# Will this change to a Trainium2 kernel pass its check?

The kernel runs 3 model parts in a row (falcon, hunyuan, whisper) on the 8 cores of one Trainium2 chip. It is written with Tile and Bass and kept as a source tree under src/, which a build step joins into one file. The check builds it, runs it in the instruction-level simulator with the race detector on, and compares the outputs with a reference. The source before the change passes.

## The change

~~~diff
--- a/src/falcon/down.py
+++ b/src/falcon/down.py
@@ -33,8 +33,14 @@
         pe = lambda: _matmuls(k, s, 0, cut, acc, f0, 4)
         return f"{tag}.0.{lo}.{f0}", mm_us(width, 4), pe, [k.hid_ready[s][f0 // 4], k.ready_down[0][f0 // 4]]
     first, last = k.plan.accumulate(bank, [step(f0) for f0 in range(0, KF, 4)], 50 + s, scope=tag)
-    final = lambda: nc.vector.tensor_tensor(k.own[s][:, cut], acc[:, :width], rest[:, cut], ALU.add)
-    return k.ops(tag)(f"{tag}.final{lo}", {"dve": (0.1 + dve_us(width), final)}, [last, *waits], 5, closes=[first])
+    op, done = k.ops(tag), k.own[s][:, cut]
+    if s < NS - 1:
+        final = lambda: nc.vector.tensor_tensor(done, acc[:, :width], rest[:, cut], ALU.add)
+        return op(f"{tag}.final{lo}", {"dve": (0.1 + dve_us(width), final)}, [last, *waits], 5, closes=[first])
+    add = lambda: nc.vector.tensor_tensor(rest[:, cut], acc[:, :width], rest[:, cut], ALU.add)
+    added = op(f"{tag}.add{lo}", {"dve": (0.1 + dve_us(width), add)}, [last, k.down_base[s]], 5, closes=[first])
+    final = lambda: nc.vector.tensor_copy(done, rest[:, cut])
+    return op(f"{tag}.final{lo}", {"dve": (dve_us(width), final)}, [added, *waits], 5.1)
 def _plan_for_peer(k, s, i, cut, bank, rest, waits):
     nc, tag, lo, width = k.nc, f"down{s}", cut.start, cut.stop - cut.start
     op, name = k.ops(tag), f"{tag}.{i}.{lo}"
@@ -55,7 +61,7 @@
     nc, tag = k.nc, f"down{s}"
     rest = k.at("rest", [P, DC], F32, f"rest{s}", plus=s * 2 * KB)
     add = lambda: nc.vector.tensor_tensor(rest[:], k.x2[s][:], k.b_down[:], ALU.add)
-    base = k.ops(tag)(f"{tag}.base", {"dve": (0.6, add)}, [k.hid_ready[s][0]], 50 + s)
+    k.down_base[s] = base = k.ops(tag)(f"{tag}.base", {"dve": (0.6, add)}, [k.hid_ready[s][0]], 50 + s)
     got, done = {c: base for c in range(0, DC, P)}, []
     for n, (i, lo, width) in enumerate(_down_order(s)):
         bank, cut, blocks = ("acc", "s0", "acc", "s1")[n % 4], slice(lo, lo + width), range(lo, lo + width, P)
--- a/src/falcon/plan.py
+++ b/src/falcon/plan.py
@@ -51,7 +51,7 @@
     tiles = receive()
     k.exchange.open(Block([*k.recv, *k.outbuf, *tiles], 26 + len(tiles)))
     loaded = k.load("guest", *plan_first(), [k.up_read[3][3]], prio=70)
-    k.here, k.stored = {}, {}
+    k.here, k.stored, k.down_base = {}, {}, {}
     for s in range(NS):
         for lo, width, ready in plan_down(k, s):
             plan_gather(k, s, lo, width, ready)
~~~

## Review

The diff splits the last down-projection sum of slice NS-1 into an add into rest and a copy into own, and drops the peer waits from the add. What does src/falcon/down.py hold around those functions, and which readers and writers of rest does it show?

~~~text
$ cat -n src/falcon/down.py | sed -n '1,80p'
1	from concourse import bass
2	from src.common.base import ALU, BF, F32, P
3	from src.common.evacuate import ACT
4	from src.common.exchange import Move
5	from src.common.handover import Rows
6	from src.common.layout import KB
7	from src.common.planner import Later, act_us, dve_us, mm_us
8	from src.common.topology import ALL_ENGINES, FAR_ENGINES, FAR_TWO_HOPS, NEAR_ENGINES, xor_index
9	from src.common.weights import Weight, rows_apart
10	from src.falcon.config import DC, KF, NS
11	def plan_load_w_down(k, i, deps, prio, pace=None):
12	    def cols_of_peer(t, n):
13	        cols = bass.ds(xor_index(k.core.on(k.nc.sync) % 4, i) * DC, DC)
14	        return rows_apart(k.ins["w_down"][t * P : (t + n) * P, cols])
15	    key = ("w_up1", "w_down1", "w_down2", "w_up0")[i]
16	    k.w_down[i] = w = Weight(k, key, cols_of_peer, KF, DC, 4, whole=True, name=f"w_down{i}")
17	    plain = lambda part: lambda: k.stream.plain(w.load(part))
18	    k.ready_down[i] = [k.load(f"w_down{i}.{part}", 0.5, plain(part), deps, prio=prio, pace=pace) for part in range(4)]
19	def _down_order(s):
20	    if s < NS - 1:
21	        return [(i, 0, DC) for i in (1, 2, 3, 0)]
22	    others = lambda lo, n: [(i, lo, n) for i in (1, 2, 3)]
23	    own = [(0, lo, P) for lo in range(0, DC, P)]
24	    return [*others(0, 256), own[0], *others(256, 128), *others(384, 128), *own[1:]]
25	def _matmuls(k, s, i, cut, acc, f0=0, count=KF):
26	    hid = lambda f: k.hid[s][:, f, :]
27	    out = acc.opened()[:, : cut.stop - cut.start]
28	    return k.w_down[i].moving(k.nc, out, hid, cut, range(f0, f0 + count))
29	def _plan_own(k, s, cut, bank, rest, waits):
30	    nc, tag, lo, width = k.nc, f"down{s}", cut.start, cut.stop - cut.start
31	    acc = Later(lambda: k.acc(bank, (P, DC), name="down"))
32	    def step(f0):
33	        pe = lambda: _matmuls(k, s, 0, cut, acc, f0, 4)
34	        return f"{tag}.0.{lo}.{f0}", mm_us(width, 4), pe, [k.hid_ready[s][f0 // 4], k.ready_down[0][f0 // 4]]
35	    first, last = k.plan.accumulate(bank, [step(f0) for f0 in range(0, KF, 4)], 50 + s, scope=tag)
36	    final = lambda: nc.vector.tensor_tensor(k.own[s][:, cut], acc[:, :width], rest[:, cut], ALU.add)
37	    return k.ops(tag)(f"{tag}.final{lo}", {"dve": (0.1 + dve_us(width), final)}, [last, *waits], 5, closes=[first])
38	def _plan_for_peer(k, s, i, cut, bank, rest, waits):
39	    nc, tag, lo, width = k.nc, f"down{s}", cut.start, cut.stop - cut.start
40	    op, name = k.ops(tag), f"{tag}.{i}.{lo}"
41	    acc = Later(lambda: k.acc(bank, (P, DC), name="down"))
42	    part = k.at("part", [P, width], BF, f"part{s}_{i}_{lo}", plus=((3 * s + i - 1) * DC + lo) * 2)
43	    def section():
44	        in_ = acc.open()[:, :width]
45	        reads = [k.hid[s][:], k.w_down[i].chunks[0][0][:]]
46	        k.drain.run(f"down{s}_{i}", reads, [(lambda: _matmuls(k, s, i, cut, acc), acc[:], ACT, part[:], part[:], in_)])
47	    a = op(name, {"pe": (mm_us(width, KF), section)}, [*k.hid_ready[s], *k.ready_down[i]], 50 + s, opens=bank)
48	    b = op(name + ".copy", {"act": (act_us(width), lambda: None)}, [a], 9, closes=[a])
49	    def plan(rank):
50	        return [Move.of(ALL_ENGINES if i == 1 else NEAR_ENGINES, part[:], [(rank ^ i, k.recv[s][:, i - 1, cut])])]
51	    c = k.send(name + ".send", lambda: k.exchange.deliver(plan, "all", [k.recv[s][:, i - 1, cut]]), [b], 8, 3.0)
52	    add = lambda: nc.vector.tensor_tensor(rest[:, cut], rest[:, cut], k.recv[s][:, i - 1, cut], ALU.add)
53	    return op(name + ".add", {"dve": (dve_us(width), add)}, [c, *waits], 50 + s)
54	def plan_down(k, s):
55	    nc, tag = k.nc, f"down{s}"
56	    rest = k.at("rest", [P, DC], F32, f"rest{s}", plus=s * 2 * KB)
57	    add = lambda: nc.vector.tensor_tensor(rest[:], k.x2[s][:], k.b_down[:], ALU.add)
58	    base = k.ops(tag)(f"{tag}.base", {"dve": (0.6, add)}, [k.hid_ready[s][0]], 50 + s)
59	    got, done = {c: base for c in range(0, DC, P)}, []
60	    for n, (i, lo, width) in enumerate(_down_order(s)):
61	        bank, cut, blocks = ("acc", "s0", "acc", "s1")[n % 4], slice(lo, lo + width), range(lo, lo + width, P)
62	        waits = list(dict.fromkeys(got[c] for c in blocks))
63	        if i == 0:
64	            done.append((lo, width, _plan_own(k, s, cut, bank, rest, waits)))
65	        else:
66	            got.update(dict.fromkeys(blocks, _plan_for_peer(k, s, i, cut, bank, rest, waits)))
67	    return done
68	def make_outbuf(k):
69	    k.outbuf = [Rows(k.at("outbuf", [P, 8, DC], BF, f"outbuf{s}", plus=8 * s * KB)) for s in range(NS)]
70	    k.own = [k.at("own", [P, DC], BF, f"own{s}", plus=s * KB) for s in range(NS - 1)] + [k.outbuf[NS - 1][:, 0, :]]
71	    k.nc.vector.memset(k.outbuf[NS - 1][:], 0.0)
72	def plan_gather(k, s, lo, width, ready):
73	    cut = slice(lo, lo + width)
74	    small = width <= P
75	    near, far = (NEAR_ENGINES, FAR_TWO_HOPS) if small else (ALL_ENGINES, FAR_ENGINES)
76	    lanes = [(), ALL_ENGINES, near, near, FAR_ENGINES, FAR_ENGINES, far, far]
77	    def gather():
78	        if s < NS - 1:
79	            k.outbuf[s].share(k.exchange, k.own[s][:], "all")
80	        else:
~~~

Lines 52-53 of src/falcon/down.py show each peer's add rewriting rest in place on the vector engine, chained through waits, while line 58 shows base as its first writer. Hazards to settle: lost order between the new add and the peer adds, earlier closing of the bank, and the order of waits on the vector engine. Line 56 shows rest as a name given to k.at, with a two-kilobyte offset per slice; the memory at that name may be shared with other tensors. Which tensors share bytes with rest, own and outbuf in the falcon map of src/common/layout.py?

~~~text
$ cat -n src/common/layout.py | sed -n '1,80p'
1	KB = 1024
2	END = 207 * KB + 512
3	SHARED = (209920, END)
4	FALCON = dict(
5	    w_up0=0, w_up1=16 * KB,
6	    x_late=0,
7	    h_in=16 * KB,
8	    w_o=32 * KB,
9	    mix_in=48 * KB,
10	    outbuf=32 * KB,
11	    own=76 * KB,
12	    h2=64 * KB,
13	    x2=80 * KB,
14	    mix_src=88 * KB,
15	    x=92 * KB, xn=100 * KB, h=108 * KB, w_qkv=124 * KB, v=148 * KB, ka=153 * KB, qa=161 * KB, pt=169 * KB,
16	    mix=181 * KB, junk=182 * KB,
17	    w_up2=92 * KB, w_up3=108 * KB, w_down1=124 * KB, w_down2=140 * KB, recv=156 * KB, part=168 * KB,
18	    rest=181 * KB,
19	)
20	FALCON_KEPT = [(189 * KB, SHARED[0])]
21	FALCON_BANKS = dict(acc=(0, 1), s0=(2,), s1=(3,), st=(4,), pv=(6, 7))
22	R4 = 0
23	R0 = R4 + 24640
24	R5 = R0 + 32768
25	E1 = R5 + 13824
26	R2 = E1 + 21440
27	R1 = R2 + 34144
28	R3 = R1 + 30976
29	E2 = R3 + 16896
30	E3 = E2 + 23904
31	HUNYUAN = dict(
32	    wmod01=R2, bm01r=R2 + 11264, wqkv=R2 + 16896, bqkvr=R2 + 28512, cond=R2 + 29568, hrows=R2 + 29920,
33	    bqkv=R2 - 1056, hT=R2, zn=R3, wmod2=R3 + 11264,
34	    w_o=R1, w_cq=R0, w_co=R2, qT=R4, kT=R4 + 3072, V=R4 + 6144, pt=R4 + 8288, mix=R4 + 22112,
35	    memx=R5, memT=R5 + 4096, wckv=R5 + 8192,
36	    wmod345=R0, p=R4, cpt=R4 + 4096, mix2=R4 + 7168, mix2T=R4 + 9984, q2=R4 + 12096, x2b=R4 + 13632, csq=R4 + 15744,
37	    qc=R5, cT=R5 + 3072, x2rows=R5 + 5184, rall=R5 + 8000, x2tok=R5 + 11072, cAll=R3,
38	    w_up=R1, part=R1 + 16896, w_down=R0, gate=R0 + 16896, hid=R0 + 22528,
39	    t4=R4, o=R4 + 5632, xb=R4 + 7168, u3=R4 + 17856, recv=R2, outg=R2 + 16896,
40	)
41	EARLY = [(E1, R2 - 1056), (E2, E3)]
42	HUNYUAN_KEPT = [(E3, SHARED[0])]
43	HUNYUAN_BANKS = dict(
44	    condT=(5,), modps=(6, 7, 3), b01ps=(5,), bqkvps=(6,), turnh=(4,), turnv=(6,),
45	    tp=(4, 5, 6, 7), qk=(3, 4), vv=(5, 6), tq=(7,),
46	    se=(0, 1, 2, 3, 4, 5, 0, 1, 2, 0, 1, 5), s=(0, 1), st=(2, 4), row=(7,), pv=(6,),
47	    ttp=(0, 1), kv=(4, 5), tkn=(6,),
48	    xot=(1, 2), mxt=(3,), acc=(0, 1, 2),
49	    cacc=(0, 1), cs=(3, 4, 7, 3, 0, 1, 4, 7), css=(2,), ctp=(5,), cpv=(6,), m2t=(2,), coacc=(0, 1, 7),
50	    mean=(3,), var=(4,), gps=(5, 6, 5), bps=(7,), xps=(6, 7),
51	    up=(0, 1, 2, 3, 4, 5), dn=(0, 1, 2, 3, 4, 0, 1, 2, 3, 4, 0, 1, 2, 3, 4, 0, 1, 0),
52	)
53	WHISPER = dict(memT=R1, w_up=R0, w_down=R2, w_coO=R0 + 22528, w_coC=R0 + 25088)
54	WHISPER_EARLY = [(E1, R2), (E2, E3), (R4 + 9280, R4 + 17856)]
55	WHISPER_BESIDE = [(R3, E2), (R1 + 15360, R1 + 16896), (R5, R5 + 11072), (R4 + 17856, R0), (R0 + 31744, R5),
56	                  (R1 + 25344, R3), (R0 + 16896, R0 + 22528)]
57	WHISPER_BEHIND = [(R1 + 16896, R1 + 25344), (R0 + 26368, R0 + 31744), (R0 + 12800, R0 + 16896), (R4, R4 + 9280),
58	                  (R2 + 12800, R2 + 16896), (R2 + 19712, R1)]
59	WHISPER_KEPT = WHISPER_BESIDE + WHISPER_BEHIND
60	WHISPER_BANKS = dict(
61	    lnA=(5,), hT=(7, 5), b_qkv=(2,), xres=(3,), qk=(6,), v=(7,),
62	    qkT=(5,), qkcT=(7,), s=(6, 5, 7), sPT=(6,), smix=(5,),
63	    memT=(0, 1), kv=(2, 3, 4), kv_late=(6, 7),
64	    x=(5, 6), gram=(7,),
65	    cqrows=(0,), cqgb=(5,), cq=(7,), cqT=(7,), cqcT=(5,),
66	    cs=(0, 3), PT=(0, 3, 1, 4), norm=(0,), co=(2,), coc=(5,),
67	    upgb=(4,), x2t=(7,), up=(0, 1, 2, 3, 4), dn=(7, 5, 0), ln3=(6,), red=(4,),
68	)
69	def _apart(what, spans):
70	    spans = sorted(spans)
71	    for (_, end), (start, _) in zip(spans, spans[1:]):
72	        assert end <= start, (what, end, start)
73	def _of(places, **sizes):
74	    return [(places[key], places[key] + size) for key, size in sizes.items()]
75	def check():
76	    for kept in (FALCON_KEPT, HUNYUAN_KEPT + EARLY, WHISPER_KEPT + WHISPER_EARLY):
77	        _apart("spans of a layer", kept + [SHARED])
78	    down = _of(FALCON, w_up0=32 * KB, outbuf=32 * KB, h2=12 * KB, own=3 * KB, x2=8 * KB, w_down1=32 * KB,
79	               recv=24 * KB, rest=8 * KB)
80	    first = _of(HUNYUAN, wmod01=11264, bm01r=5632, wqkv=11616, bqkvr=1056, cond=352, hrows=192, bqkv=1056)
~~~

Layout lines 7-18 put rest at 181 KB beside mix and junk, outbuf at 32 KB and recv at 156 KB, and line 21 gives acc banks 0 and 1, s0 bank 2, s1 bank 3. The order of the new operations hangs on the planner named in line 7 of src/falcon/down.py. How does src/common/planner.py handle opens, closes, dependencies and order, and which operation does it pick first when priorities differ?

~~~text
$ cat -n src/common/planner.py | sed -n '1,80p'
1	from src.common.ordering import under, wait_for
2	def mm_us(n, count=1):
3	    return count * max(n / 1950.0 + 0.0005, 0.026)
4	def act_us(n, scaled=False):
5	    return (0.27 if scaled else 0.18) + n / 1200.0
6	def dve_us(n, rate=1):
7	    return 0.07 + n / (960.0 * rate)
8	SEM_US = 0.12
9	class Op:
10	    __slots__ = ("name", "ways", "deps", "prio", "opens", "closes", "lag", "end", "seq", "engine", "last", "pace")
11	    def __init__(self, name, ways, deps, prio, opens, closes, lag, seq, pace):
12	        self.name, self.ways, self.prio, self.lag = name, ways, prio, lag
13	        self.opens = (opens,) if isinstance(opens, str) else opens or ()
14	        self.closes = [c if isinstance(c, tuple) else (c, c.opens[0]) for c in closes]
15	        self.deps = [d for d in (*deps, pace) if d is not None]
16	        self.seq, self.end, self.engine, self.last, self.pace = seq, None, None, None, pace
17	class Later:
18	    def __init__(self, make):
19	        self.make, self.tile = make, None
20	    def open(self):
21	        self.tile = self.make()
22	        return self.tile
23	    def opened(self):
24	        return self.open() if self.tile is None else self.tile
25	    def __getitem__(self, key):
26	        return self.tile[key]
27	class Planner:
28	    def __init__(self, tc, exchange, banks):
29	        self.tc, self.nc, self.exchange, self.ops = tc, tc.nc, exchange, []
30	        self.clock = {"sp": 0.9}
31	        self.slots, self.turn, self.log = {}, {}, []
32	        for tag, n in banks.items():
33	            self.add_banks(tag, n)
34	    def add_banks(self, tag, n):
35	        self.slots[tag], self.turn[tag] = [0.0] * n, 0
36	    def op(self, name, ways, deps=(), prio=0, opens=None, closes=(), lag=SEM_US, pace=None, scope=None):
37	        if scope:
38	            ways = {engine: (us, under(self.nc, scope, emit)) for engine, (us, emit) in ways.items()}
39	        one = Op(name, ways, deps, prio, opens, list(closes), lag, len(self.ops), pace)
40	        self.ops.append(one)
41	        return one
42	    def accumulate(self, tag, steps, prio, after=None, scope=None):
43	        first = prev = None
44	        for name, us, emit, deps in steps:
45	            opens = tag if first is None else None
46	            prev = self.op(name, {"pe": (us, emit)}, [prev or after, *deps], prio, opens=opens, scope=scope)
47	            first = first or prev
48	        return first, prev
49	    def load(self, name, mbytes, emit, deps=(), prio=0, pace=None):
50	        return self.op(name, {"sp": (mbytes / 0.29, emit)}, deps, prio, lag=2.3, pace=pace)
51	    def send(self, name, emit, deps, prio, lag):
52	        return self.op(name, {"pool": (0.5, emit)}, deps, prio, lag=lag, scope=name)
53	    def settle(self, name, group, sent, us, prio):
54	        a = self.op(name + ".wait", {name: (us, lambda: None)}, [sent], lag=0.0)
55	        return self.op(name, {"pool": (0.1, lambda: self.exchange.settle(group))}, [a], prio, scope=name)
56	    def _start(self, o, eng):
57	        ready = 0.0
58	        for d in o.deps:
59	            ready = max(ready, d.end + (d.lag if d.engine != eng else 0.0))
60	        for tag in o.opens:
61	            slot = self.slots[tag][self.turn[tag]]
62	            if slot is None:
63	                return None
64	            ready = max(ready, slot)
65	        return max(ready, self.clock.get(eng, 0.0))
66	    def _pick(self, avail):
67	        first, able = {}, {}
68	        for o in avail:
69	            found = [(s + cost, s, eng) for eng, (cost, _) in o.ways.items() if (s := self._start(o, eng)) is not None]
70	            if found:
71	                _, start, eng = min(found)
72	                able.setdefault(eng, []).append((start, o))
73	                first[eng] = min(first.get(eng, start), start)
74	        assert able, "planner: every available op waits for a PSUM bank, such as " + avail[0].name
75	        eng = min(first, key=first.get)
76	        start, o = min(
77	            ((start, o) for start, o in able[eng] if start <= first[eng] + 0.02), key=lambda so: (so[1].prio, so[1].seq)
78	        )
79	        return o, eng, start
80	    def run(self):
~~~

Lines 56-79 show that the planner chooses by modelled start and then prio and seq; the dependencies that the diff gives the new add force it neither before nor after the peer adds in the plan. How does run at line 80 emit the chosen operation, and does it touch banks or dependencies beyond those lists?

~~~text
$ cat -n src/common/planner.py | sed -n '80,139p'
80	    def run(self):
81	        waits, users, avail, held = {}, {}, [], {}
82	        for o in self.ops:
83	            pending = [d for d in o.deps if d.end is None]
84	            for d in pending:
85	                users.setdefault(d, []).append(o)
86	            if pending:
87	                waits[o] = len(pending)
88	            else:
89	                avail.append(o)
90	        self.ops = []
91	        while avail:
92	            o, eng, start = self._pick(avail)
93	            avail.remove(o)
94	            for tag in o.opens:
95	                turn = self.turn[tag]
96	                held[o, tag], self.slots[tag][turn] = turn, None
97	                self.turn[tag] = (turn + 1) % len(self.slots[tag])
98	            cost, emit = o.ways[eng]
99	            o.engine, o.end = eng, start + cost
100	            self.clock[eng] = o.end
101	            self.log.append((start, o.end, eng, o.name))
102	            o.last = emit()
103	            if o.pace:
104	                wait_for(self.tc, o.last, o.pace.last, "pacing")
105	            for opener, tag in o.closes:
106	                assert (opener, tag) in held, f"planner: {o.name} closes {opener.name}, which holds no bank"
107	                self.slots[tag][held.pop((opener, tag))] = o.end + SEM_US
108	            for u in users.get(o, ()):
109	                waits[u] -= 1
110	                if not waits[u]:
111	                    del waits[u]
112	                    avail.append(u)
113	        assert not waits, "planner: unreachable ops, such as " + next(iter(waits)).name
114	def in_order(words, jobs):
115	    for word in words.split():
116	        jobs[word[0]](*map(int, word[1:]))
117	class Background:
118	    def __init__(self, stream, units, clash, mark):
119	        self.stream, self.units, self.clash, self.mark = stream, units, clash, mark
120	        self.evacuate, self.pending = None, ""
121	        self.loads = []
122	    def run(self, names, load=True):
123	        for name in names.split():
124	            assert not self.clash(self.pending, name), (self.pending, name)
125	            after = self.units.pop(name)()
126	            self.settle()
127	            self.evacuate, self.pending = after, name
128	            if self.loads and load:
129	                self.stream.behind([self.loads.pop(0)], self.mark())
130	    def settle(self):
131	        if self.evacuate:
132	            self.evacuate()
133	        self.evacuate, self.pending = None, ""
~~~

Run emits each chosen operation at once, line 102, and frees the bank at line 107 when the closer is emitted; the add is the last reader of acc in the diff. Hazard added: tiles of the next layer could lie on rest at 181-189 KB. Lines 78-79 of src/common/layout.py hold the down check list. Which sets does the layout check hold apart from rest?

~~~text
$ cat -n src/common/layout.py | sed -n '75,110p'
75	def check():
76	    for kept in (FALCON_KEPT, HUNYUAN_KEPT + EARLY, WHISPER_KEPT + WHISPER_EARLY):
77	        _apart("spans of a layer", kept + [SHARED])
78	    down = _of(FALCON, w_up0=32 * KB, outbuf=32 * KB, h2=12 * KB, own=3 * KB, x2=8 * KB, w_down1=32 * KB,
79	               recv=24 * KB, rest=8 * KB)
80	    first = _of(HUNYUAN, wmod01=11264, bm01r=5632, wqkv=11616, bqkvr=1056, cond=352, hrows=192, bqkv=1056)
81	    _apart("hunyuan's first weights beside falcon's down phase", down + FALCON_KEPT + first)
82	    x = [(FALCON["outbuf"], FALCON["outbuf"] + 24 * KB)]
83	    norm = _of(HUNYUAN, hT=16896, zn=4096, wmod2=5632, w_o=30976, memx=13824, qT=8288)
84	    _apart("hunyuan's x beside its first stages", x + norm + first[2:] + EARLY + HUNYUAN_KEPT)
85	    ffn = _of(HUNYUAN, w_up=16896, part=8448, w_down=16896, gate=5632, hid=9216, t4=6336, xb=2112, u3=4608,
86	              recv=33792, cAll=16896, rall=3072, x2tok=2112)
87	    _apart("whisper's first weights beside hunyuan's ffn", ffn + HUNYUAN_KEPT + WHISPER_EARLY)
88	    down = _of(HUNYUAN, part=8448, w_down=16896, hid=9216, t4=5632, o=2112, recv=33792, x2tok=2112)
89	    down += _of(WHISPER, memT=15360)
90	    _apart("whisper's first stages beside hunyuan's down projection", down + HUNYUAN_KEPT + WHISPER_EARLY + WHISPER_BESIDE)
91	    late = _of(WHISPER, memT=15360, w_up=12800, w_down=12800, w_coO=2560, w_coC=1280)
92	    outg = (HUNYUAN["outg"], HUNYUAN["outg"] + 2816)
93	    _apart("whisper's x beside its own tiles", late + WHISPER_KEPT + WHISPER_EARLY + [outg])
~~~

Layout line 81 checks the first weights against rest. Bank hazard remains: the new add releases acc or s1 earlier, and a peer section through k.drain.run may open it next. How does Drain in src/common/evacuate.py order its matmuls?

~~~text
$ cat -n src/common/evacuate.py | sed -n '1,75p'
1	from src.common.base import ACTF, ALU
2	ACT, DVE = "act", "dve"
3	def copy(nc, engine, out, in_):
4	    return nc.scalar.copy(out=out, in_=in_) if engine == ACT else nc.vector.tensor_copy(out, in_)
5	def shift(nc, engine, out, in_, bias):
6	    if engine == ACT:
7	        return nc.scalar.activation(out, in_, ACTF.Identity, bias=bias)
8	    return nc.vector.tensor_scalar(out, in_, bias, None, ALU.add)
9	def scale_shift(nc, engine, out, in_, scale, bias):
10	    if engine == ACT:
11	        return nc.scalar.activation(out, in_, ACTF.Identity, bias=bias, scale=scale)
12	    return nc.vector.tensor_scalar(out, in_, scale, bias, ALU.mult, ALU.add)
13	def scale(nc, engine, out, in_, factor):
14	    if engine == ACT:
15	        return nc.scalar.activation(out, in_, ACTF.Copy, scale=factor)
16	    return nc.vector.tensor_scalar(out, in_, factor, None, ALU.mult)
17	def gelu(nc, out, in_, bias):
18	    return nc.scalar.activation(out, in_, ACTF.Gelu_apprx_tanh, bias=bias)
19	def spread(col, n):
20	    return col.unsqueeze(2).to_broadcast([col.shape[0], col.shape[1], n])
21	def hi_lo(nc, hi, lo, x):
22	    nc.vector.tensor_copy(hi, x)
23	    nc.vector.tensor_tensor(out=lo, in0=x, in1=hi, op=ALU.subtract)
24	class Drain:
25	    def __init__(self, tc):
26	        self.tc, self.nc, self.sems = tc, tc.nc, {}
27	    def _sem(self, engine):
28	        if engine not in self.sems:
29	            self.sems[engine] = self.tc.alloc_semaphore("drain_" + engine)
30	        return self.sems[engine]
31	    def run(self, name, reads, parts):
32	        done = {}
33	        for engine in dict.fromkeys(part[2] for part in parts):
34	            mine = [part for part in parts if part[2] == engine]
35	            done[self._sem(engine), len(mine)] = [x for _, bank, _, tile, _, _ in mine for x in (tile, bank)]
36	        done[self._sem("pe"), len(parts)] = reads
37	        with self.tc.tile_critical(name=name, done=done):
38	            for matmuls, *_ in parts:
39	                matmuls().then_inc(self.sems["pe"], 1)
40	            for n, (_, _, engine, _, out, in_) in enumerate(parts):
41	                (self.nc.scalar if engine == ACT else self.nc.vector).wait_ge(self.sems["pe"], n + 1)
42	                copy(self.nc, engine, out, in_).then_inc(self.sems[engine], 1)
~~~

Lines 31-42 of src/common/evacuate.py show sections on PE and ACT counted by their own semaphores, with the vector engine absent for the falcon peers; Tile's rule is not shown. Which docs/ lines state how Tile orders dependent accesses, one-engine pairs and critical sections?

~~~text
$ grep -rnE 'same engine|one engine|tile_critical|wait_inc|in place|in-place|priority' docs
(library or docs, not printed)
~~~

The grep pointed, among others, to lines 86-140, 206 and 312 of docs/trainium-docs/programming-models/02-tile.md: Tile's scheduler, critical sections, the done map. What do lines 80-145 say about order and the waits of a section?

~~~text
$ cat -n docs/trainium-docs/programming-models/02-tile.md | sed -n '72,146p'
(library or docs, not printed)
~~~

The page's line 110 says that Tile keeps dependencies, not the written order, and names a manual schedule among the ways to change this. The vector queue hazard depends on whether the planned order is pinned. Which lines of src/ pin a written order, or define DC, NS and the bank ring?

~~~text
$ grep -rnE 'keep_order|written_order|ordered\(|trace_order|EngineType|tile\.Tile|def bank|taken\[|NS, |^NS|^DC|DC =|NS =|reuse_waits' src
src/common/base.py:3:ALU, ACTF, ENG = mybir.AluOpType, mybir.ActivationFunctionType, mybir.EngineType
src/common/arena.py:15:    def bank(self, name, shape, dtype, bank):
src/common/arena.py:62:    def bank(self, key, shape, dtype, at=None, name=None):
src/common/arena.py:65:            at = banks[self.taken[key] % len(banks)]
src/common/arena.py:66:            self.taken[key] += 1
src/falcon/config.py:6:NS = 4
src/falcon/config.py:9:DC = D // 4
~~~

How does bank, line 62 of src/common/arena.py, pick the next bank of acc, s0 or s1?

~~~text
$ cat -n src/common/arena.py | sed -n '56,80p'
56	    def ring(self, key, shape, dtype, n=1, frame=None):
57	        if key in self.banks:
58	            return Ring(self.arena, key, shape, dtype, banks=self.banks[key])
59	        if key in self.places:
60	            return Ring(self.arena, key, shape, dtype, self.places[key], n)
61	        return Ring(self.arena, key, shape, dtype, self.frame(frame).take(n * bytes_of(shape, dtype)), n)
62	    def bank(self, key, shape, dtype, at=None, name=None):
63	        if at is None:
64	            banks = self.banks[key]
65	            at = banks[self.taken[key] % len(banks)]
66	            self.taken[key] += 1
67	        return self.arena.bank(name or key, shape, dtype, at)
~~~

The grep gave NS = 4 and DC = D // 4 without a pinned vector order; bank, lines 62-67 of src/common/arena.py, takes banks in rotation, as the planner's turn does at lines 94-97. The page text on Tile's own tracking of ordinary tiles stays partly unread. Does the changed kernel pass the check?

## Verdict

1. For slice 3 the change adds acc into rest after the own matmuls and base; a copy to own follows that add and the peer adds.
2. Before, final read acc and rest after the waits at down.py line 37. Now the planner leaves the new add free of the peer adds at line 52. Both are vector read-modify-writes of rest through ordinary tile accesses, so either order gives the sum, up to F32 rounding. The copy lists added and waits.
3. Memory: rest3 starts at 181 + 3 * 2 = 187 KB and ends at 189 KB (down.py line 56, layout line 18), where FALCON_KEPT begins. Layout line 81 checks the first weights against rest.
4. Banks: the new add is the last acc reader and the closer. planner.py lines 94-107 and arena.py lines 62-67 rotate alike, so an earlier close keeps them in step.
5. Counts: the gather still depends on the copy. Drain counts involve PE and ACT for these peers.
6. In the plan the new add lists the last own matmuls and base, and no peer's send, so no new cycle appeared in the lines read.
7. Open: the line where Tile states its tracking of ordinary tile accesses, and the build's ordering settings, were not read. The risk that weighs most is a lost update of rest; Tile's dependencies likely prevent it.

Forecast: passes.

## The check

~~~text
tile_stack_falcon_hunyuan_whisper.py: 51 modules, 3495 lines
Relative error of output 0 in the simulator: 4.741e-03
Relative error of output 1 in the simulator: 5.486e-03
Relative error of output 2 in the simulator: 7.070e-03
1 passed
~~~

## What the pass rests on

The check passed, with relative errors of 4.741e-03, 5.486e-03 and 7.070e-03, so the verdict holds; the output does not show why. The lines read make the copy into own wait in the plan for added and for waits. Does the kernel still give right values when that copy no longer waits for the peer adds?

The entries in waits on the final operation of src/falcon/down.py make the planner emit the copy into own after the last peer add of its columns. Without them the planner may emit the copy once added is done, while the peer sums are still travelling. Tile would then order the later peer adds behind that copy, as a write after a read, and own would leave for core 0 without those sums. The kernel should fail in the comparison with the reference, with no race and no deadlock.

~~~diff
--- a/src/falcon/down.py
+++ b/src/falcon/down.py
@@ -40,7 +40,7 @@
     add = lambda: nc.vector.tensor_tensor(rest[:, cut], acc[:, :width], rest[:, cut], ALU.add)
     added = op(f"{tag}.add{lo}", {"dve": (0.1 + dve_us(width), add)}, [last, k.down_base[s]], 5, closes=[first])
     final = lambda: nc.vector.tensor_copy(done, rest[:, cut])
-    return op(f"{tag}.final{lo}", {"dve": (dve_us(width), final)}, [added, *waits], 5.1)
+    return op(f"{tag}.final{lo}", {"dve": (dve_us(width), final)}, [added], 5.1)
 def _plan_for_peer(k, s, i, cut, bank, rest, waits):
     nc, tag, lo, width = k.nc, f"down{s}", cut.start, cut.stop - cut.start
     op, name = k.ops(tag), f"{tag}.{i}.{lo}"
~~~

The build succeeds and the run ends without a race report. The comparison likely fails with wrong values in an output that depends on slice 3, because own lacks peer sums there.

~~~text
tile_stack_falcon_hunyuan_whisper.py: 51 modules, 3495 lines
Relative error of output 0 in the simulator: 1.082e-01
Relative error of output 1 in the simulator: 5.486e-03
Relative error of output 2 in the simulator: 7.070e-03
E   AssertionError: relative error 1.082473e-01 > 2e-2 in output 0
E   assert 0.1082472897652882 < 0.02
1 failed
~~~

## Why

In src/falcon/down.py the slice-3 change adds acc into rest without listing the peer adds, but the copy from rest into own lists added and waits, and waits holds the last peer add of its columns. With waits taken off the copy alone, the relative error of output 0 rose from 4.741e-03 to 1.082e-01 and the check failed, while outputs 1 and 2 kept theirs. The runs do not isolate the order of the new add against the peer adds, the closing of the bank by the new add or the dependency on base. In both passing versions the operation that writes own for slice 3 listed the last peer add of its columns; the version whose slice-3 copy did not list it gave wrong values in output 0.

Read before the verdict: src/falcon/down.py:1-80, src/common/layout.py:1-80, src/common/planner.py:1-80, src/common/planner.py:80-139, src/common/layout.py:75-110, src/common/evacuate.py:1-75, docs/trainium-docs/programming-models/02-tile.md:72-146, src/common/arena.py:56-80.
